# Will this change to a Trainium2 kernel pass its check?

The kernel runs 3 model parts in a row (persimmon, moonl, qwen317) on the 8 cores of one Trainium2 chip. It is written with Tile and Bass and kept as a source tree under src/, which a build step joins into one file. The check builds it, runs it in the instruction-level simulator with the race detector on, and compares the outputs with a reference. The source before the change passes.

## The change

~~~diff
--- a/src/common/fold.py
+++ b/src/common/fold.py
@@ -2,8 +2,8 @@
 from src.common.order import hold
 from src.common.tables import adder
 Op = mybir.AluOpType
-def fold(job, received, rows, width, banks, base, out, bias=None):
-    pe, dve, marks = job.pe, job.dve, []
+def fold(job, received, rows, width, banks, base, out, bias=None, first_row=0):
+    pe, dve, marks, part = job.pe, job.dve, [], slice(first_row, rows)
     job.touch(job.mem.table16)
     for n in range(width // 512):
         bank, cut = banks.next(), slice(512 * n, 512 * n + 512)
@@ -16,7 +16,7 @@
             last = pe.matmul(bank.f32[:rows, :], adder(job, j, rows), tile[:, cut], start=first, stop=ends)
         full = job.P.tick(last)
         hold(dve, full)
-        bank.free = job.V.tick(dve.tensor_tensor(out[:, cut], bank.f32[:rows, :], base[:, cut], Op.add))
+        bank.free = job.V.tick(dve.tensor_tensor(out[part, cut], bank.f32[part, :], base[part, cut], Op.add))
         marks.append(bank.free)
     return marks, full
 
--- a/src/common/products.py
+++ b/src/common/products.py
@@ -1,10 +1,10 @@
 from concourse import mybir
 from src.common.order import hold
 Act = mybir.ActivationFunctionType
-def partial_sums(job, banks, rows, blocks, weights, width, out, wait=(), tokens=128):
+def partial_sums(job, banks, rows, blocks, weights, chunks, out, wait=(), tokens=128):
     pe, marks = job.pe, []
     hold(pe, *wait)
-    for n in range(width // 512):
+    for n in chunks:
         bank, cut = banks.next(), slice(512 * n, 512 * n + 512)
         job.touch(bank.pair)
         hold(pe, bank.free)
--- a/src/moonl/mlp.py
+++ b/src/moonl/mlp.py
@@ -38,5 +38,5 @@
     job.touch(m.hid2T, m.wdn2)
     rows = lambda k: m.hid2T[:, k, tile, :]
     weights = lambda k, cut: m.wdn2[:, k, cut]
-    return partial_sums(job, banks, rows, HIDDEN_BLOCKS, weights, WIDTH, out, (wait, *job.wdn2_marks))
+    return partial_sums(job, banks, rows, HIDDEN_BLOCKS, weights, range(WIDTH // 512), out, (wait, *job.wdn2_marks))
 
--- a/src/persimmon/mlp.py
+++ b/src/persimmon/mlp.py
@@ -33,10 +33,10 @@
         self.ready = slot.free
         job.results.append(full)
         return full
-def down(job, tile, out, banks, wait):
+def down(job, tile, out, banks, wait, chunks=range(WIDTH // 512)):
     m = job.mem
     job.touch(m.hidT, m.wdn)
     rows = lambda k: m.hidT[:, k, tile, :]
     weights = lambda k, cut: m.wdn[:, k, cut]
-    return partial_sums(job, banks, rows, HIDDEN_BLOCKS, weights, WIDTH, out, wait)
+    return partial_sums(job, banks, rows, HIDDEN_BLOCKS, weights, chunks, out, wait)
 
--- a/src/persimmon/tail.py
+++ b/src/persimmon/tail.py
@@ -1,15 +1,15 @@
 from src.common.fold import fold
 from src.common.order import hold
-from src.persimmon.config import HALVES, TILES, WIDTH
-ROWS = 48
-def rows_out(job, half, banks):
-    m = job.mem
+from src.persimmon.config import TILES, WIDTH
+def rows_out(job, tiles, banks):
+    m, half = job.mem, tiles[0] // 3
     rows, res = getattr(m, f"rows{half}"), getattr(m, f"res{half}")
-    received = [getattr(m, f"recv{t}") for t in HALVES[half]]
+    received, first = [getattr(m, f"recv{t}") for t in tiles], tiles[0] % 3
     job.touch(res, m.ones, m.bias_rows)
     hold(job.pe, job.bias_row_marks[1], job.ones_ready)
     bias = m.ones[32:33, :], m.bias_rows[32:33, :]
-    marks, read = fold(job, list(enumerate(received)), ROWS, WIDTH, banks, res, rows, bias)
+    places = [(t % 3, r) for t, r in zip(tiles, received)]
+    marks, read = fold(job, places, 16 * (tiles[-1] % 3 + 1), WIDTH, banks, res, rows, bias, 16 * first)
     job.result([rows, *received], [*marks, read])
     return marks
 def pages(job):
--- a/src/qwen317/finish.py
+++ b/src/qwen317/finish.py
@@ -7,7 +7,7 @@
     job.touch(m.mixT3, m.wo3)
     rows = lambda g: m.mixT3[:].rearrange("p (b g) -> p b g", g=GROUP)[:, :, g]
     weights = lambda g, cut: m.wo3[:, g, cut]
-    copies, _ = partial_sums(job, banks, rows, GROUP, weights, WIDTH, out, (mixed, job.wo3_mark), SEQUENCES)
+    copies, _ = partial_sums(job, banks, rows, GROUP, weights, range(WIDTH // 512), out, (mixed, job.wo3_mark), SEQUENCES)
     job.result([m.y3], copies)
 def total(job, received, banks):
     m = job.mem
--- a/src/schedule.py
+++ b/src/schedule.py
@@ -86,7 +86,7 @@
     return getattr(job.mem, f"rows{half}")[: m_config.rows(half), : m_config.WIDTH]
 def enter_moonl(job, half):
     m = job.mem
-    job.tail_marks[half] = p_tail.rows_out(job, half, m.ring(6, 7))[-1:]
+    job.tail_marks[half] = p_tail.rows_out(job, m_config.HALVES[half], m.ring(6, 7))[-1:]
     return m_enter.norm(job, half, own_rows(job, half), job.tail_marks[half], m.entry_normed)
 def persimmon_down_moonl_entry(job):
     m, x = job.mem, job.exchange
@@ -96,7 +96,7 @@
     flips = (m.banks[4], m.banks[5])
     if True:
         banks = m.ring(0, 1, 2, 3)
-        for t in range(6):
+        for t in range(5):
             rows = sender(job)(t)
             with job.section():
                 if t == 3:
@@ -104,38 +104,43 @@
                     m_attention.silence_copy(job)
                 if t == 4:
                     normed = enter_moonl(job, 0)
-                copies, lowered = p_mlp.down(job, t, rows, banks, (job.up_ready, *job.wdn_marks))
+                copies, _ = p_mlp.down(job, t, rows, banks, (job.up_ready, *job.wdn_marks))
                 job.result([rows], copies)
             x.scatter(received[t][:], rows[:])
-            if t == 4:
-                with job.section():
-                    own, flipped = m_enter.flip(job, 0, m.entry_normed, normed, "moonl_g_a", flips)
-                x.gather(m.tokens0[:], own[:])
-        projection = m_project.Projection(job)
+        with job.section():
+            own, flipped = m_enter.flip(job, 0, m.entry_normed, normed, "moonl_g_a", flips)
+        x.gather(m.tokens0[:], own[:])
+        projection, rows = m_project.Projection(job), m.send2
+        job.wdn2_marks, job.kcache_marks = [None] * 2, [None] * 4
         with job.section():
             ready = m_enter.latent(job, 0, own, flipped, m.banks[6])
-            job.wdn2_marks, job.kcache_marks = [None] * 2, [None] * 4
+            first, _ = p_mlp.down(job, 5, rows, banks, (), range(2))
+            lat = m_enter.flip_latent(job, 0, ready, m.banks[7])
+            job.touch(rows)
+        x.gather(m.latent0[:], lat[:])
+        with job.section():
+            normed = enter_moonl(job, 1)
+            rest, lowered = p_mlp.down(job, 5, rows, banks, (), range(2, 4))
+            job.result([rows], [*first, *rest])
+            own, flipped = m_enter.flip(job, 1, m.entry_normed, normed, "moonl_g_a", flips)
             m_plan.load_down(job, 0, [lowered])
+        x.gather(m.tokens1[:], own[:])
+        x.scatter(received[5][:], rows[:])
+        with job.section():
             m_project.turn_tables(job, m.banks[4], [lowered])
-            lat = m_enter.flip_latent(job, 0, ready, m.banks[7])
-        x.gather(m.latent0[:], lat[:])
-        with job.section():
-            normed = enter_moonl(job, 1)
+            ready = m_enter.latent(job, 1, own, flipped, m.banks[6])
             asked = projection.queries(0)
             job.result([m.tokens0], [asked])
             m_plan.load_down(job, 1, [asked])
-            own, flipped = m_enter.flip(job, 1, m.entry_normed, normed, "moonl_g_a", flips)
-        x.gather(m.tokens1[:], own[:])
+            lat = m_enter.flip_latent(job, 1, ready, m.banks[7])
+        x.gather(m.latent1[:], lat[:])
+        attention = m_attention.begin(job, projection.marks)
+        steps = attention.tiles(range(5), sender(job))
         with job.section():
             projection.arrange(0)
             q_plan.load_keys(job, (0, 1), [projection.keys_values(0)])
-        attention = m_attention.begin(job, projection.marks)
-        steps = attention.tiles(range(5), sender(job))
-        with job.section():
-            ready = m_enter.latent(job, 1, own, flipped, m.banks[6])
             advance(steps, 4)
-            lat = m_enter.flip_latent(job, 1, ready, m.banks[7])
-        x.gather(m.latent1[:], lat[:])
+            p_tail.rows_out(job, (5,), m.ring(0, 1, 7))
         with job.section():
             advance(steps, 2)
             projection.banks, projection.swap_banks = m.ring(0, 1, 7), m.ring(4)
~~~

## Review

The diff moves the tail of tile 5 in persimmon_down_moonl_entry so that the rows_out called by enter_moonl for half 1 comes before the scatter of tile 5, while a separate rows_out for tile 5 alone comes after it. This look from the hunk in src/schedule.py asks what order the changed function has before the diff.

~~~text
$ cat -n src/schedule.py | sed -n '76,155p'
76	            p_middle.flip_half(job, 1, normed, (m.banks[4], m.banks[5]))
77	        x.gather(m.gathered1[:], m.flipped1[:])
78	        with job.section():
79	            up.blocks(0, range(4, 8))
80	        with job.section():
81	            raised = up.blocks(1, range(8))
82	            m_plan.load_gate_up(job, [raised])
83	            m_plan.load_attention(job, [raised])
84	    job.up_ready = up.ready
85	def own_rows(job, half):
86	    return getattr(job.mem, f"rows{half}")[: m_config.rows(half), : m_config.WIDTH]
87	def enter_moonl(job, half):
88	    m = job.mem
89	    job.tail_marks[half] = p_tail.rows_out(job, half, m.ring(6, 7))[-1:]
90	    return m_enter.norm(job, half, own_rows(job, half), job.tail_marks[half], m.entry_normed)
91	def persimmon_down_moonl_entry(job):
92	    m, x = job.mem, job.exchange
93	    received = numbered(m, "recv", range(6))
94	    gathers = [m.tokens0, m.tokens1, m.latent0, m.latent1]
95	    job.tail_marks, job.normed2_read, job.latn_read = [None, None], None, None
96	    flips = (m.banks[4], m.banks[5])
97	    if True:
98	        banks = m.ring(0, 1, 2, 3)
99	        for t in range(6):
100	            rows = sender(job)(t)
101	            with job.section():
102	                if t == 3:
103	                    m_project.widen_angles(job)
104	                    m_attention.silence_copy(job)
105	                if t == 4:
106	                    normed = enter_moonl(job, 0)
107	                copies, lowered = p_mlp.down(job, t, rows, banks, (job.up_ready, *job.wdn_marks))
108	                job.result([rows], copies)
109	            x.scatter(received[t][:], rows[:])
110	            if t == 4:
111	                with job.section():
112	                    own, flipped = m_enter.flip(job, 0, m.entry_normed, normed, "moonl_g_a", flips)
113	                x.gather(m.tokens0[:], own[:])
114	        projection = m_project.Projection(job)
115	        with job.section():
116	            ready = m_enter.latent(job, 0, own, flipped, m.banks[6])
117	            job.wdn2_marks, job.kcache_marks = [None] * 2, [None] * 4
118	            m_plan.load_down(job, 0, [lowered])
119	            m_project.turn_tables(job, m.banks[4], [lowered])
120	            lat = m_enter.flip_latent(job, 0, ready, m.banks[7])
121	        x.gather(m.latent0[:], lat[:])
122	        with job.section():
123	            normed = enter_moonl(job, 1)
124	            asked = projection.queries(0)
125	            job.result([m.tokens0], [asked])
126	            m_plan.load_down(job, 1, [asked])
127	            own, flipped = m_enter.flip(job, 1, m.entry_normed, normed, "moonl_g_a", flips)
128	        x.gather(m.tokens1[:], own[:])
129	        with job.section():
130	            projection.arrange(0)
131	            q_plan.load_keys(job, (0, 1), [projection.keys_values(0)])
132	        attention = m_attention.begin(job, projection.marks)
133	        steps = attention.tiles(range(5), sender(job))
134	        with job.section():
135	            ready = m_enter.latent(job, 1, own, flipped, m.banks[6])
136	            advance(steps, 4)
137	            lat = m_enter.flip_latent(job, 1, ready, m.banks[7])
138	        x.gather(m.latent1[:], lat[:])
139	        with job.section():
140	            advance(steps, 2)
141	            projection.banks, projection.swap_banks = m.ring(0, 1, 7), m.ring(4)
142	            asked = projection.queries(1)
143	            job.result([m.tokens1], [asked])
144	            projection.arrange(1)
145	            full = projection.keys_values(1)
146	            q_plan.load_keys(job, (2, 3), [asked])
147	            q_plan.load_small(job, [asked])
148	    return attention, steps, full
149	def moonl_attention(job, attention, steps, projected):
150	    m, x = job.mem, job.exchange
151	    received = numbered(m, "recv", range(5))
152	    narrow = lambda t: t[:, : m_config.WIDTH]
153	    if True:
154	        for t in range(5):
155	            with job.section():
~~~

The lines show the old order: rows_out for half 1 after the scatter of tile 5, then attention.tiles(range(5), sender(job)). The hazards are send2, recv5, rows1 and res1, which are held longer. This look, from names in the hunk, asks where these tiles are placed and who uses them.

~~~text
$ grep -rnE 'send[0-9]|sender|recv5|"recv|rows1|res1|\bwdn\b|wdn2\b|rows\{|res\{|send\{|recv\{|HALVES|def rows' src
src/moonl/config.py:5:HALVES = ((0, 1, 2), (3, 4))
src/moonl/config.py:8:def rows(half):
src/moonl/config.py:9:    return 16 * len(HALVES[half])
src/moonl/tail.py:3:from src.moonl.config import HALVES, WIDTH, rows
src/moonl/tail.py:4:def rows_out(job, half, banks, only=None):
src/moonl/tail.py:6:    out, res = getattr(m, f"yrows{half}"), getattr(m, f"res2{half}")
src/moonl/tail.py:7:    tiles = [t for t in HALVES[half] if only in (None, t)]
src/moonl/tail.py:8:    received = [getattr(m, f"recv{t}") for t in tiles]
src/moonl/tail.py:9:    places = [(t - HALVES[half][0], r[:, :WIDTH]) for t, r in zip(tiles, received)]
src/moonl/tail.py:15:    return [(getattr(m, f"leaf{t}"), getattr(m, f"yrows{t // 3}")[16 * (t % 3) : 16 * (t % 3) + 16, :]) for t in tiles]
src/moonl/mlp.py:4:from src.moonl.config import BLOCKS, HALVES, HIDDEN_BLOCKS, WIDTH
src/moonl/mlp.py:13:        tokens, tiles = getattr(m, f"tokens{half}"), HALVES[half]
src/moonl/mlp.py:38:    job.touch(m.hid2T, m.wdn2)
src/moonl/mlp.py:40:    weights = lambda k, cut: m.wdn2[:, k, cut]
src/moonl/project.py:4:from src.moonl.config import BLOCKS, HALVES, HEADS, LATENT_BLOCKS, PLAIN, SCALE, TILES
src/moonl/project.py:32:        job, pe, width = self.job, self.job.pe, 128 * len(HALVES[half])
src/moonl/project.py:40:        for t in HALVES[half]:
src/moonl/project.py:44:        tokens, tiles = getattr(m, f"tokens{half}"), HALVES[half]
src/moonl/project.py:76:        job, m, dve, tiles = self.job, self.job.mem, self.job.dve, HALVES[half]
src/moonl/project.py:87:        job, m, pe, dve, act, tiles = self.job, self.job.mem, self.job.pe, self.job.dve, self.job.act, HALVES[half]
src/moonl/plan.py:28:    put("wdn2", (128, 4, 1536), BF16, 139264, (7, 10))
src/moonl/plan.py:54:    put("yrows1", (32, 1536), BF16, 177152, (10, 11))
src/moonl/plan.py:98:    job.touch(m.wdn2)
src/moonl/plan.py:100:    job.wdn2_marks[part] = job.stream.load(m.wdn2[:, ks, :], w[:, ks, :], after)
src/moonl/middle.py:3:from src.moonl.config import HALVES, WIDTH, rows
src/moonl/middle.py:7:    x, res = getattr(m, f"rows{half}"), getattr(m, f"res2{half}")
src/moonl/middle.py:8:    received = [getattr(m, f"recv{t}") for t in HALVES[half]]
src/schedule.py:24:def sender(job):
src/schedule.py:25:    return lambda tile: getattr(job.mem, f"send{tile % 3}")
src/schedule.py:40:        steps = p_attention.begin(job).tiles(range(6), sender(job))
src/schedule.py:57:    received = numbered(m, "recv", range(6))
src/schedule.py:86:    return getattr(job.mem, f"rows{half}")[: m_config.rows(half), : m_config.WIDTH]
src/schedule.py:93:    received = numbered(m, "recv", range(6))
src/schedule.py:100:            rows = sender(job)(t)
src/schedule.py:133:        steps = attention.tiles(range(5), sender(job))
src/schedule.py:151:    received = numbered(m, "recv", range(5))
src/schedule.py:193:    received = numbered(m, "recv", range(6))
src/schedule.py:198:            rows = sender(job)(t)
src/schedule.py:206:    x.stack_rows(narrow(received[5]), m.yrows1[16:32, :])
src/schedule.py:209:        normed = q_enter.pick(job, m.recv5, q_banks)
(65 lines in all)
~~~

The output ended at 40 of 65 lines; it shows sender picking send{tile % 3} and wdn2 placed at 139264 by src/moonl/plan.py line 28, but not the placement of rows1, res1 or wdn. This read around line 28 asks which offsets and periods the moonl tiles hold.

~~~text
$ cat -n src/moonl/plan.py | sed -n '1,80p'
1	import concourse.bass as bass
2	import numpy as np
3	from src.common import attend
4	from src.common.arena import BF16, F32
5	EIGHT, FOUR = ("core_a", "core_b", "hbm"), ("core_a", "core_b")
6	SHARDS = {
7	    "moonl_w_q": (None, FOUR),
8	    "moonl_w_lift": (None, FOUR),
9	    "moonl_w_o": (FOUR, None),
10	    "moonl_w_gate": (None, EIGHT),
11	    "moonl_w_up": (None, EIGHT),
12	    "moonl_w_down": (EIGHT, None),
13	}
14	VECTORS = [f"moonl_{n}" for n in ("g_a", "g_c", "g_m")]
15	def place(mem):
16	    put = mem.place
17	    put("tokens0", (128, 8, 12, 48), BF16, 24576, (5, 9))
18	    put("tokens1", (128, 8, 12, 32), BF16, 33792, (5, 9))
19	    put("latent0", (128, 8, 4, 48), BF16, 39936, (5, 7))
20	    put("latent1", (128, 8, 4, 32), BF16, 43008, (5, 7))
21	    put("v2", (128, 5, 256), BF16, 45056, (7, 8))
22	    put("krT", (128, 5, 128), BF16, 47616, (7, 8))
23	    put("wq2", (128, 12, 384), BF16, 49152, (1, 7))
24	    put("wkv", (128, 12, 448), BF16, 58368, (1, 7))
25	    put("wlift", (128, 3, 512), BF16, 69120, (1, 7))
26	    put("wgu", (128, 12, 1024), BF16, 73728, (5, 9))
27	    put("wo2", (128, 2, 1536), BF16, 98304, (5, 8))
28	    put("wdn2", (128, 4, 1536), BF16, 139264, (7, 10))
29	    put("qnT", (128, 2, 5, 128), BF16, 151552, (7, 8))
30	    put("knT", (128, 2, 5, 128), BF16, 154112, (7, 8))
31	    put("hid2T", (128, 4, 5, 128), BF16, 151552, (9, 10))
32	    put("res20", (48, 1536), F32, 156672, (8, 11))
33	    put("res21", (32, 1536), F32, 164864, (8, 11))
34	    attend.place(mem, "m_", 173056, (8, 8))
35	    put("own0", (128, 12, 48), BF16, 193536, (5, 10))
36	    put("ownlat0", (128, 4, 48), BF16, 194688, (5, 10))
37	    put("own1", (128, 12, 32), BF16, 195072, (5, 10))
38	    put("ownlat1", (128, 4, 32), BF16, 195840, (5, 10))
39	    put("entry_normed", (48, 1536), BF16, 156672, (6, 7))
40	    put("middle_normed", (48, 1536), BF16, 130048, (8, 9))
41	    put("lat32", (48, 128), F32, 104448, (5, 7))
42	    put("latn", (48, 512), BF16, 104960, (5, 7))
43	    put("room3", (128, 8), F32, 210816, (5, 11))
44	    put("own_angles", (48, 2, 2, 32), BF16, 210848, (1, 7))
45	    put("angles2", (128, 2, 5, 32), BF16, 211104, (1, 7))
46	    put("odd_flag", (128, 1), F32, 211744, (0, 8))
47	    put("qrT", (128, 5, 128), BF16, 122880, (7, 8))
48	    put("wide_angles", (128, 2, 5, 128), BF16, 176896, (5, 7))
49	    put("latp", (128, 3, 5, 128), BF16, 173056, (7, 7))
50	    put("qt", (128, 384), F32, 135424, (7, 7))
51	    put("qx", (128, 384), F32, 136960, (7, 7))
52	    put("qraw", (128, 384), BF16, 138496, (7, 7))
53	    put("yrows0", (48, 1536), BF16, 103424, (10, 11))
54	    put("yrows1", (32, 1536), BF16, 177152, (10, 11))
55	    for t in range(5):
56	        put(f"leaf{t}", (128, 1536), BF16, 90112 + 3072 * (t - 3) if t > 2 else 139264 + 3072 * t, (10, 11) if t > 2 else (11, 11))
57	    for i in range(2):
58	        put(f"turn2_{i}", (128, 5, 128), F32, 124160 + 2560 * i, (7, 7))
59	        put(f"silu{i}", (128, 384), F32, 134144 + 1536 * i, (9, 9))
60	def load_projections(job, after):
61	    m, ins, load = job.mem, job.ins, job.stream.load
62	    job.touch(m.wq2, m.wkv, m.wlift, m.angles2, m.own_angles, m.odd_flag)
63	    odd = job.rank % 2
64	    by_block = lambda name: ins[f"moonl_{name}"].rearrange("(k p) c -> p k c", p=128)
65	    job.wkv_mark = load(m.wkv[:], by_block("w_kv"), after)
66	    job.wq2_marks = []
67	    for h in range(2):
68	        for first, width, at in ((0, 128, 128 * h), (128, 64, 256 + 64 * h)):
69	            src = by_block("w_q")[:, :, bass.ds(odd * 192 + (192 * h + first), width)]
70	            job.wq2_marks.append(load(m.wq2[:, :, at : at + width], src, after))
71	    job.wlift_mark = load(m.wlift[:], by_block("w_lift")[:, :, bass.ds(odd * 256, 512)], after)
72	    job.angle2_marks = []
73	    for j, n in enumerate(("cos", "sin")):
74	        src = ins[f"moonl_{n}"]
75	        job.angle2_marks.append(load(m.angles2[:, j], src.rearrange("(t p) c -> p t c", p=128)))
76	        for t in range(5):
77	            half, at = t // 3, 16 * (t % 3)
78	            own = src[bass.ds(job.rank * 16 + 128 * t, 16), :]
79	            job.angle2_marks.append(load(m.own_angles[at : at + 16, half, j, :], own))
80	    flags = job.nc.inline_tensor(np.repeat(np.array([[1.0], [0.0]], np.float32), 128, axis=1), name="odd_flags")
~~~

From the same truncated output: the persimmon side of the memory plan was cut off. This search for the put calls asks which file and lines place wdn, hidT, rows, res, send and recv, with which offsets and periods.

~~~text
$ grep -rnE 'put\(|def put|def period|def enter_phase|begin_phase' src/persimmon
src/persimmon/plan.py:13:    put("first0", (128, 8, 16, 48), BF16, 0, (0, 0))
src/persimmon/plan.py:14:    put("first1", (128, 8, 16, 48), BF16, 12288, (0, 0))
src/persimmon/plan.py:15:    put("gathered0", (128, 8, 16, 48), BF16, 24576, (1, 4))
src/persimmon/plan.py:16:    put("gathered1", (128, 8, 16, 48), BF16, 36864, (1, 4))
src/persimmon/plan.py:17:    put("hT", (128, 16, 768), BF16, 24576, (0, 0))
src/persimmon/plan.py:19:        put(f"recv{i}", (128, 2048), BF16, 4096 * i, (1, 11))
src/persimmon/plan.py:20:    put("wqkv", (128, 3, 16, 256), BF16, 49152, (0, 0))
src/persimmon/plan.py:21:    put("wup", (128, 16, 1024), BF16, 73728, (0, 4))
src/persimmon/plan.py:22:    put("wdn", (128, 8, 2048), BF16, 106496, (0, 6))
src/persimmon/plan.py:23:    put("wo", (128, 2, 2048), BF16, 139264, (0, 2))
src/persimmon/plan.py:24:    put("qkT", (128, 4, 768), BF16, 147456, (1, 2))
src/persimmon/plan.py:25:    put("v", (128, 6, 256), BF16, 153600, (0, 2))
src/persimmon/plan.py:26:    put("hidT", (128, 8, 6, 128), BF16, 139264, (3, 6))
src/persimmon/plan.py:28:        put(f"qk{i}", (128, 8, 64), F32, 156672 + 2048 * i, (0, 0))
src/persimmon/plan.py:29:        put(f"turned{i}", (128, 8, 64), F32, 160768 + 2048 * i, (0, 0))
src/persimmon/plan.py:30:        put(f"squares{i}", (128, 8, 64), F32, 164864 + 2048 * i, (0, 0))
src/persimmon/plan.py:31:        put(f"crossed{i}", (128, 8, 32), F32, 168960 + 1024 * i, (0, 0))
src/persimmon/plan.py:32:        put(f"qkr{i}", (128, 512), BF16, 171008 + 1024 * i, (0, 0))
src/persimmon/plan.py:33:        put(f"qk_sums{i}", (128, 16), F32, 192256 + 64 * i, (0, 0))
src/persimmon/plan.py:34:    put("turn_a", (128, 6, 2, 64), F32, 186112, (0, 0))
src/persimmon/plan.py:35:    put("turn_b", (128, 6, 2, 32), F32, 189184, (0, 0))
src/persimmon/plan.py:36:    put("angles", (128, 2, 6, 16), BF16, 177792, (0, 0))
src/persimmon/plan.py:37:    put("head_gain", (128, 2, 64), F32, 183744, (0, 0))
src/persimmon/plan.py:38:    put("small_rows", (1, 896), BF16, 184256, (0, 0))
src/persimmon/plan.py:39:    put("norm_cols16", (128, 2, 16), BF16, 179968, (0, 0))
src/persimmon/plan.py:40:    put("norm_cols", (128, 2, 16), F32, 180032, (0, 0))
src/persimmon/plan.py:41:    put("qkv_bias", (128, 768), BF16, 190720, (0, 0))
src/persimmon/plan.py:42:    put("normed0", (48, 2048), BF16, 147456, (0, 0))
src/persimmon/plan.py:43:    put("normed1", (48, 2048), BF16, 173056, (0, 0))
src/persimmon/plan.py:44:    put("table32", (128, 560), F32, 181248, (0, 0))
src/persimmon/plan.py:45:    put("vec_rows", (128, 128), BF16, 183488, (0, 0))
src/persimmon/plan.py:46:    put("res0", (48, 2048), F32, 156672, (1, 5))
src/persimmon/plan.py:47:    put("res1", (48, 2048), F32, 164864, (1, 7))
src/persimmon/plan.py:49:        put(f"relu{i}", (128, 384), F32, 151552 + 1536 * i, (3, 4))
src/persimmon/plan.py:52:        put(f"send{i}", (128, 2048), BF16, 181248 + 4096 * i, (1, 10))
src/persimmon/plan.py:53:    put("flipped0", (128, 16, 48), BF16, 193536, (0, 4))
src/persimmon/plan.py:54:    put("flipped1", (128, 16, 48), BF16, 195072, (0, 4))
src/persimmon/plan.py:55:    put("rows0", (48, 2048), BF16, 196608, (0, 11))
src/persimmon/plan.py:56:    put("rows1", (48, 2048), BF16, 200704, (0, 11))
src/persimmon/plan.py:58:        put(f"page{t}", (128, 2048), BF16, 49152 + 4096 * t, (9, 9))
(47 lines in all)
~~~

The moonl lines show wdn2 at 139264, and src/persimmon/plan.py line 26 shows hidT at the same 139264; res1 runs to period 7. The hazards now are hidT against load_down, turn tables over wdn, send2, the banks and the exchange order. From calls in the hunk, this search asks where section, touch, result, scatter, gather, ring and hold are defined.

~~~text
$ grep -rnE 'def (section|touch|result|scatter|gather|ring|next|tick|hold|place|load|begin|advance|enter|latent|flip|flip_latent|norm|queries|arrange|keys_values|turn_tables|load_down|load_keys|tiles|stack_rows)\b|period' src
src/qwen317/plan.py:10:def place(mem):
src/qwen317/plan.py:39:def load_keys(job, parts, after):
src/qwen317/enter.py:29:def flip(job, normed, bank):
src/moonl/project.py:15:def turn_tables(job, bank, after):
src/moonl/project.py:42:    def queries(self, half):
src/moonl/project.py:75:    def arrange(self, half):
src/moonl/project.py:86:    def keys_values(self, half):
src/moonl/plan.py:15:def place(mem):
src/moonl/plan.py:96:def load_down(job, part, after):
src/moonl/enter.py:8:def norm(job, half, src, wait, normed):
src/moonl/enter.py:17:def flip(job, half, normed, ready, gain, banks):
src/moonl/enter.py:25:def latent(job, half, own, flipped, bank):
src/moonl/enter.py:48:def flip_latent(job, half, ready, flip_bank):
src/moonl/attention.py:35:def begin(job, marks):
src/common/arena.py:19:    def place(self, name, shape, dtype, at, phases):
src/common/arena.py:32:    def ring(self, *numbers):
src/common/stream.py:6:    def load(self, dst, src, after=()):
src/common/stream.py:17:    def load(self, dst, src):
src/common/order.py:8:    def tick(self, inst):
src/common/order.py:12:def hold(engine, *marks):
src/common/order.py:19:    def next(self):
src/common/exchange.py:19:    def scatter(self, dst, src):
src/common/exchange.py:21:    def gather(self, dst, src):
src/common/exchange.py:23:    def stack_rows(self, dst, src):
src/common/job.py:19:    def section(self):
src/common/job.py:27:    def touch(self, *tensors):
src/common/job.py:32:    def result(self, tensors, marks):
src/common/attend.py:7:def place(mem, prefix, at, phases):
src/common/attend.py:13:def advance(steps, n):
src/common/attend.py:35:    def tiles(self, tiles, send):
src/common/attend.py:78:    def flip(self, u):
src/persimmon/norm_in.py:33:def arrange(job, half):
src/persimmon/opening.py:25:    def norm(self, half):
src/persimmon/opening.py:36:    def arrange(self, half):
src/persimmon/opening.py:46:    def begin(self, t):
src/persimmon/opening.py:50:    def flip(self, t, bank):
src/persimmon/plan.py:11:def place(mem):
src/persimmon/attention.py:25:def begin(job):
src/persimmon/rotate.py:48:    def begin(self, t, full, qk_bank, v_bank):
src/persimmon/rotate.py:82:    def flip(self, t, s, bank):
(42 lines in all)
~~~

The search pointed to src/common/job.py lines 19 to 32 for section, touch and result, and to order.py, arena.py and exchange.py for the rest. The send2 section touches rows after its first copies, so this read asks what a section, a touch and a result do to waits and releases of a tile.

~~~text
$ cat -n src/common/job.py | sed -n '1,60p'
1	from contextlib import contextmanager
2	from src.common.arena import Arena
3	from src.common.exchange import Exchange
4	from src.common.order import Clock, hold
5	from src.common.stream import Stream
6	class Job:
7	    def __init__(self, tc, ins, outs):
8	        self.tc, self.nc, self.ins, self.outs = tc, tc.nc, ins, outs
9	        nc = tc.nc
10	        self.pe, self.dve, self.act, self.pool, self.sp = nc.tensor, nc.vector, nc.scalar, nc.gpsimd, nc.sync
11	        self.P, self.V, self.A, self.G = (Clock(tc, f"{n}_count") for n in ("pe", "dve", "act", "pool"))
12	        self.mem = Arena(nc)
13	        self.early, self.late = tc.alloc_semaphore("section_open"), tc.alloc_semaphore("section_result")
14	        self.stream = Stream(self, depth=12)
15	        self.exchange = Exchange(self)
16	        self.rank, self.rank_on_act = self.sp.partition_id(), self.act.partition_id()
17	        self.done, self.results = None, []
18	    @contextmanager
19	    def section(self):
20	        self.done, self.results = {(self.early, 1): [], (self.late, 1): []}, []
21	        with self.tc.tile_critical(done=self.done):
22	            self.pe.nop().then_inc(self.early, 1)
23	            yield
24	            hold(self.pool, *self.results)
25	            self.pool.nop().then_inc(self.late, 1)
26	        self.done = None
27	    def touch(self, *tensors):
28	        listed = self.done[self.early, 1]
29	        for t in tensors:
30	            if all(t.name != x.name for x in listed):
31	                listed.append(t[:])
32	    def result(self, tensors, marks):
33	        self.done[self.late, 1] += [t[:] for t in tensors]
34	        self.results += marks
~~~

The lines show touched tensors released by a PE count at section open and results by the pool after held marks; Tile's own waits are not shown. The diff runs enter_moonl for half 1 earlier and latent before queries(0). This read of src/moonl/enter.py, found by the search, asks what norm, flip, latent and flip_latent hold and write.

~~~text
$ cat -n src/moonl/enter.py | sed -n '1,60p'
1	from concourse import mybir
2	from src.common.flip import flip_rows
3	from src.common.norms import inverse_root
4	from src.common.order import hold
5	from src.common.tables import column
6	from src.moonl.config import BLOCKS, EPS, LATENT, LATENT_BLOCKS, WIDTH, rows
7	Op, Act = mybir.AluOpType, mybir.ActivationFunctionType
8	def norm(job, half, src, wait, normed):
9	    m, n = job.mem, rows(half)
10	    room = m.room3
11	    job.touch(normed, room)
12	    hold(job.act, *wait, job.normed2_read)
13	    squared = job.A.tick(job.act.activation(normed[:n, :], src, Act.Square, accum_out=room[:n, 0:1]))
14	    scaled = inverse_root(job, room[:n, 1:2], room[:n, 0:1], 1.0 / WIDTH, EPS, squared)
15	    hold(job.dve, scaled)
16	    return job.V.tick(job.dve.tensor_scalar(normed[:n, :], src, room[:n, 1:2], None, Op.mult))
17	def flip(job, half, normed, ready, gain, banks):
18	    m, n = job.mem, rows(half)
19	    out = getattr(m, f"own{half}")
20	    job.touch(normed, m.vec_cols)
21	    block = lambda k: normed[:n, 128 * k : 128 * k + 128]
22	    marks, job.normed2_read = flip_rows(job, block, n, BLOCKS, banks, out, lambda k: column(job, gain, k), None, (ready,))
23	    job.result([out], marks)
24	    return out, marks
25	def latent(job, half, own, flipped, bank):
26	    m, n, pe, act, dve = job.mem, rows(half), job.pe, job.act, job.dve
27	    lat, room, spin = m.latn, m.room3, m.lat32
28	    job.touch(own, m.wkv, lat, room, spin, m.own_angles, bank.pair)
29	    hold(pe, *flipped, job.wkv_mark, bank.free)
30	    for k in range(BLOCKS):
31	        last = pe.matmul(bank.f32[:n, :448], own[:, k, :], m.wkv[:, k, :], start=k == 0, stop=k == BLOCKS - 1)
32	    full = job.P.tick(last)
33	    hold(act, full, job.latn_read)
34	    squared = job.A.tick(act.activation(lat[:n, :LATENT], bank.f32[:n, :LATENT], Act.Square, accum_out=room[:n, 2:3]))
35	    scaled = inverse_root(job, room[:n, 3:4], room[:n, 2:3], 1.0 / LATENT, EPS, squared)
36	    hold(dve, scaled, *job.angle2_marks)
37	    dve.tensor_scalar(lat[:n, :LATENT], bank.f32[:n, :LATENT], room[:n, 3:4], None, Op.mult)
38	    cos, sin = m.own_angles[:n, half, 0, :], m.own_angles[:n, half, 1, :]
39	    lo, hi = bank.f32[:n, LATENT : LATENT + 32], bank.f32[:n, LATENT + 32 : LATENT + 64]
40	    for i, (a, b) in enumerate(((lo, cos), (hi, sin), (hi, cos), (lo, sin))):
41	        bank.free = job.V.tick(dve.tensor_tensor(spin[:n, 32 * i : 32 * i + 32], a, b, Op.mult))
42	    hold(dve, bank.free)
43	    for copy in range(2):
44	        at = LATENT + 64 * copy
45	        dve.tensor_tensor(lat[:n, at : at + 32], spin[:n, 0:32], spin[:n, 32:64], Op.subtract)
46	        ready = job.V.tick(dve.tensor_tensor(lat[:n, at + 32 : at + 64], spin[:n, 64:96], spin[:n, 96:128], Op.add))
47	    return ready
48	def flip_latent(job, half, ready, flip_bank):
49	    m, n, pe, act = job.mem, rows(half), job.pe, job.act
50	    out, lat = getattr(m, f"ownlat{half}"), m.latn
51	    job.touch(lat, m.table16, m.vec_cols, flip_bank.pair)
52	    hold(pe, ready, flip_bank.free)
53	    for k in range(LATENT_BLOCKS + 1):
54	        piece = flip_bank.b16[:, n * k : n * k + n]
55	        last = pe.transpose(piece, lat[:n, 128 * k : 128 * k + 128], job.ident[:n, :n])
56	    job.latn_read = job.P.tick(last)
57	    hold(act, job.latn_read)
58	    for k in range(LATENT_BLOCKS):
59	        act.activation(out[:, k, :], flip_bank.b16[:, n * k : n * k + n], Act.Copy, scale=column(job, "moonl_g_c", k))
60	    flip_bank.free = job.A.tick(act.activation(out[:, 3, :], flip_bank.b16[:, 3 * n : 4 * n], Act.Copy))
~~~

Lines 12, 29, 33 and 52 show norm held on tail_marks and normed2_read, latent on flipped, bank.free and latn_read, flip_latent on ready and bank.free. So both halves are ordered there. The diff puts begin ahead of arrange(0): this read of src/moonl/project.py asks what turn_tables and queries hold, and what marks are.

~~~text
$ cat -n src/moonl/project.py | sed -n '12,91p'
12	            dst = m.wide_angles[:, j, :, 32 * part : 32 * part + 32]
13	            sign = -1.0 if j == 1 and part % 2 == 0 else 1.0
14	            job.widened = job.G.tick(pool.tensor_scalar(dst, m.angles2[:, j], sign, None, Op.mult))
15	def turn_tables(job, bank, after):
16	    m, pe, act = job.mem, job.pe, job.act
17	    job.touch(m.turn2_0, m.turn2_1, m.wide_angles, m.table16, bank.pair)
18	    for j, table in enumerate((m.turn2_0, m.turn2_1)):
19	        hold(pe, job.widened, bank.free)
20	        for t in range(TILES):
21	            last = pe.transpose(bank.b16[:, 128 * t : 128 * t + 128], m.wide_angles[:, j, t, :], job.ident)
22	        hold(act, job.P.tick(last), *after)
23	        src = bank.b16[:, : 128 * TILES].rearrange("p (t i) -> p t i", t=TILES)
24	        bank.free = job.turn2_ready = job.A.tick(act.activation(table[:], src, Act.Copy, scale=SCALE))
25	class Projection:
26	    def __init__(self, job):
27	        m = job.mem
28	        self.job, self.banks, self.swap_banks = job, m.ring(0, 1, 2, 3), m.ring(4, 5)
29	        self.marks = {n: [None] * TILES for n in ("qn", "qr", "kn", "kr", "v")}
30	        self.turned = self.moved = None
31	    def columns(self, half, weights, blocks, source):
32	        job, pe, width = self.job, self.job.pe, 128 * len(HALVES[half])
33	        bank = self.banks.next()
34	        job.touch(bank.pair)
35	        hold(pe, bank.free)
36	        for k in range(blocks):
37	            last = pe.matmul(bank.f32[:, :width], weights(k), source(k), start=k == 0, stop=k == blocks - 1)
38	        return bank, job.P.tick(last)
39	    def note(self, name, half, mark):
40	        for t in HALVES[half]:
41	            self.marks[name][t] = mark
42	    def queries(self, half):
43	        job, m, pe, dve, act, V = self.job, self.job.mem, self.job.pe, self.job.dve, self.job.act, self.job.V
44	        tokens, tiles = getattr(m, f"tokens{half}"), HALVES[half]
45	        width, part = 128 * len(tiles), slice(tiles[0], tiles[-1] + 1)
46	        source = lambda k: tokens[:, :, k, :]
47	        by_core = lambda ap: ap.rearrange("p (r t i) -> p r t i", r=8, t=len(tiles))
48	        by_tile = lambda ap: ap.rearrange("p t (r i) -> p r t i", r=8)
49	        job.touch(m.wq2, m.qnT, m.qrT, m.table16, m.turn2_0, m.turn2_1, m.qraw, m.qt, m.qx)
50	        hold(pe, *job.wq2_marks)
51	        raw = m.qraw[:, :width]
52	        bank, full = self.columns(half, lambda k: m.wq2[:, k, 256:], BLOCKS, source)
53	        hold(act, full, self.turned)
54	        dst = by_tile(raw.rearrange("p (t c) -> p t c", t=len(tiles)))
55	        bank.free = copied = job.A.tick(act.activation(dst, by_core(bank.f32[:, :width]), Act.Copy))
56	        for h in range(HEADS):
57	            bank, full = self.columns(half, lambda k: m.wq2[:, k, PLAIN * h : PLAIN * h + PLAIN], BLOCKS, source)
58	            hold(act, full)
59	            dst = by_tile(m.qnT[:, h, part, :])
60	            bank.free = job.A.tick(act.activation(dst, by_core(bank.f32[:, :width]), Act.Copy, scale=SCALE))
61	            self.note("qn", half, bank.free)
62	        swapped = self.swap_banks.next()
63	        job.touch(swapped.pair)
64	        hold(pe, copied, swapped.free)
65	        done = job.P.tick(pe.matmul(swapped.f32[:, :width], swap(job), raw, start=True, stop=True))
66	        flat = lambda t: t[:, part, :].rearrange("p t c -> p (t c)")
67	        hold(dve, copied, job.turn2_ready)
68	        dve.tensor_tensor(m.qt[:, :width], raw, flat(m.turn2_0), Op.mult)
69	        hold(dve, done)
70	        swapped.free = V.tick(dve.tensor_tensor(m.qx[:, :width], swapped.f32[:, :width], flat(m.turn2_1), Op.mult))
71	        hold(dve, swapped.free)
72	        self.turned = V.tick(dve.tensor_tensor(flat(m.qrT), m.qt[:, :width], m.qx[:, :width], Op.add))
73	        self.note("qr", half, self.turned)
74	        return full
75	    def arrange(self, half):
76	        job, m, dve, tiles = self.job, self.job.mem, self.job.dve, HALVES[half]
77	        latent, part = getattr(m, f"latent{half}"), slice(tiles[0], tiles[-1] + 1)
78	        job.touch(m.krT, m.latp)
79	        by_tile = lambda ap: ap.rearrange("p t (r i) -> p r t i", r=8)
80	        for k in range(LATENT_BLOCKS + 1):
81	            dst = m.latp[:, k, part, :] if k < LATENT_BLOCKS else m.krT[:, part, :]
82	            moved = dve.tensor_copy(by_tile(dst), latent[:, :, k, :].rearrange("p r (t i) -> p r t i", i=16))
83	        self.moved = job.V.tick(moved)
84	        self.note("kr", half, self.moved)
85	        job.result([latent], [self.moved])
86	    def keys_values(self, half):
87	        job, m, pe, dve, act, tiles = self.job, self.job.mem, self.job.pe, self.job.dve, self.job.act, HALVES[half]
88	        part, width = slice(tiles[0], tiles[-1] + 1), 128 * len(tiles)
89	        job.touch(m.wlift, m.knT, m.v2, m.latp)
90	        hold(pe, job.wlift_mark, self.moved)
91	        source = lambda k: m.latp[:, k, part, :].rearrange("p t c -> p (t c)")
~~~

turn_tables holds job.widened, bank.free and lowered; queries holds job.turn2_ready; marks is a dict of lists filled later, those of qn, qr, kn and kr by note (lines 29 and 39 to 41). Begin's use of it is still open. rows_out of tile 5 now follows load_keys: this search asks where ones, bias_rows, the key cache and attention tiles lie, and who calls the changed functions.

~~~text
$ grep -rnE '"(ones|bias_rows|table16)"|put\(.*cache|place\(|put\(f?"k|partial_sums\(|rows_out\(|\bROWS\b|\bTILES\b.*for|tail_marks|bias_row_marks|ones_ready|m\.(ones|bias_rows)|kcache_marks|stream.load\(m.k|return last|return marks, |lowered' src
src/qwen317/config.py:2:ROWS, HEAD, PAST, PAST_BLOCKS = 32, 128, 512, 4
src/qwen317/project.py:4:from src.qwen317.config import BLOCKS, EPS, HEAD, ROWS
src/qwen317/project.py:10:    out = bank.f32[:ROWS, :]
src/qwen317/project.py:33:    spread = m.stats3[:, 4:6].unsqueeze(2).broadcast_to([ROWS, 2, HEAD])
src/qwen317/plan.py:10:def place(mem):
src/qwen317/plan.py:12:    put("kcache", (128, 16, 512), BF16, 106496, (7, 11))
src/qwen317/plan.py:15:    put("vcache", (128, 16, 4, 128), BF16, 73728, (10, 11))
src/qwen317/plan.py:44:        job.kcache_marks[i] = job.stream.load(m.kcache[:, 4 * i : 4 * i + 4, :], src[:, 4 * i : 4 * i + 4], after)
src/qwen317/finish.py:10:    copies, _ = partial_sums(job, banks, rows, GROUP, weights, WIDTH, out, (mixed, job.wo3_mark), SEQUENCES)
src/qwen317/prepare.py:11:        hold(pe, bank.free, job.kcache_marks[pair // 2])
src/qwen317/attend.py:5:from src.qwen317.config import GROUP, HEAD, PAST, PAST_BLOCKS, ROWS, SEQUENCES
src/qwen317/attend.py:16:    flipped = job.P.tick(pe.transpose(flip_bank.b16[:, :ROWS], m.qkr3[:, 0, :], job.ident[:ROWS, :ROWS]))
src/qwen317/attend.py:18:    flip_bank.free = job.V.tick(spread(job, m.spread_q[:], flip_bank.b16[:, :ROWS]))
src/qwen317/attend.py:25:        last = pe.matmul(bank.f32[:ROWS, :], m.spread_q[:, b, :], m.kcache[:, b, :], start=b == 0, stop=b == SEQUENCES - 1)
src/qwen317/attend.py:32:    last = V.tick(dve.tensor_reduce(s(7), bank.f32[:ROWS, :], AX.X, Op.max))
src/qwen317/attend.py:36:    bank.free = job.A.tick(act.activation(m.p3[:], bank.f32[:ROWS, :], Act.Exp, bias=s(8), accum_out=s(9)))
src/qwen317/attend.py:49:        piece = flip_bank.b16[:, ROWS * j : ROWS * j + ROWS]
src/qwen317/attend.py:50:        last = pe.transpose(piece, m.p3[:, 128 * j : 128 * j + 128], job.ident[:ROWS, :ROWS])
src/qwen317/attend.py:54:        flip_bank.free = V.tick(spread(job, m.spread_p[:, j], flip_bank.b16[:, ROWS * j : ROWS * j + ROWS]))
src/qwen317/attend.py:56:    out = bank.f32[:ROWS, :HEAD]
src/qwen317/attend.py:67:    flipped = job.P.tick(pe.transpose(flip_bank.b16[:, :ROWS], m.mixr3[:], job.ident[:ROWS, :ROWS]))
src/qwen317/attend.py:69:    flip_bank.free = V.tick(dve.tensor_copy(m.mixT3[:], flip_bank.b16[:, :ROWS]))
src/moonl/tail.py:4:def rows_out(job, half, banks, only=None):
src/moonl/mlp.py:41:    return partial_sums(job, banks, rows, HIDDEN_BLOCKS, weights, WIDTH, out, (wait, *job.wdn2_marks))
src/moonl/project.py:29:        self.marks = {n: [None] * TILES for n in ("qn", "qr", "kn", "kr", "v")}
src/moonl/plan.py:15:def place(mem):
src/moonl/plan.py:22:    put("krT", (128, 5, 128), BF16, 47616, (7, 8))
src/moonl/plan.py:30:    put("knT", (128, 2, 5, 128), BF16, 154112, (7, 8))
src/moonl/plan.py:34:    attend.place(mem, "m_", 173056, (8, 8))
src/moonl/attention.py:25:    def mix_place(self, head):
src/moonl/middle.py:10:    hold(job.dve, *job.tail_marks[half])
src/schedule.py:89:    job.tail_marks[half] = p_tail.rows_out(job, half, m.ring(6, 7))[-1:]
src/schedule.py:90:    return m_enter.norm(job, half, own_rows(job, half), job.tail_marks[half], m.entry_normed)
src/schedule.py:95:    job.tail_marks, job.normed2_read, job.latn_read = [None, None], None, None
src/schedule.py:107:                copies, lowered = p_mlp.down(job, t, rows, banks, (job.up_ready, *job.wdn_marks))
src/schedule.py:117:            job.wdn2_marks, job.kcache_marks = [None] * 2, [None] * 4
src/schedule.py:118:            m_plan.load_down(job, 0, [lowered])
src/schedule.py:119:            m_project.turn_tables(job, m.banks[4], [lowered])
src/schedule.py:205:        m_tail.rows_out(job, 1, m.ring(6, 7), only=4)
src/schedule.py:212:        m_tail.rows_out(job, 1, m.ring(6, 7))
(92 lines in all)
~~~

kcache lies at 106496 inside wdn and is loaded after keys_values(0); src/moonl/middle.py line 10 holds tail_marks. The placement of ones and bias_rows was cut off and begin stays open. The diff calls fold with place (2, recv5) alone: this search asks how fold sets start and what partial_sums returns.

~~~text
$ grep -rnE 'start=|first = |first, |ends|"ones"|"bias_rows"|return .*(marks|full)|collective|dram_tensor|self\.(turn|count|sem)|place\(|ring\(|bank.free\)|enumerate\(rec|if bias|mem\.banks|full = job.P.tick' src/common
src/common/flip.py:11:        hold(pe, bank.free)
src/common/flip.py:14:        full = job.P.tick(last)
src/common/flip.py:19:                last = job.act.activation(out[:, k, :], piece, Act.Identity, bias=bias(k) if bias else 0.0, scale=gain(k))
src/common/flip.py:20:            elif bias:
src/common/flip.py:25:        marks.append(bank.free)
src/common/flip.py:26:    return marks, full
src/common/products.py:10:        hold(pe, bank.free)
src/common/products.py:12:            last = pe.matmul(bank.f32[:tokens, :], rows(k), weights(k, cut), start=k == 0, stop=k == blocks - 1)
src/common/products.py:13:        full = job.P.tick(last)
src/common/products.py:20:        marks.append(bank.free)
src/common/products.py:21:    return marks, full
src/common/warm.py:5:        hold(job.pe, job.tables_ready, bank.free)
src/common/warm.py:7:            job.pe.matmul(bank.f32, job.ident, job.mem.table16[:, :512], start=True, stop=True)
src/common/arena.py:19:    def place(self, name, shape, dtype, at, phases):
src/common/arena.py:24:        for other, lo, hi, first, last in self.placed:
src/common/arena.py:32:    def ring(self, *numbers):
src/common/stream.py:4:        self.job, self.depth, self.count = job, depth, 0
src/common/stream.py:5:        self.sems = [job.tc.alloc_semaphore(f"load{i}") for i in range(depth)]
src/common/stream.py:7:        sp, lap, sem = self.job.sp, self.count // self.depth, self.sems[self.count % self.depth]
src/common/stream.py:12:        self.count += 1
src/common/stream.py:16:        self.engine, self.sem, self.count = engine, job.tc.alloc_semaphore(name), 0
src/common/stream.py:18:        self.engine.dma_start(dst, src).then_inc(self.sem, 16)
src/common/stream.py:19:        self.count += 1
src/common/stream.py:21:        return Mark(self.sem, 16 * self.count)
src/common/tables.py:30:    m, at, first = job.mem, 0, {}
src/common/tables.py:38:    job.vec_first, job.vec_count, job.vec_landed = first, at, batch.landed()
src/common/tables.py:42:    hold(job.pe, job.tables_ready, job.vec_landed, bank.free)
src/common/order.py:7:        self.sem, self.n = tc.alloc_semaphore(name), 0
src/common/order.py:9:        inst.then_inc(self.sem, 1)
src/common/order.py:11:        return Mark(self.sem, self.n)
src/common/fold.py:11:        hold(pe, bank.free)
src/common/fold.py:12:        if bias:
src/common/fold.py:13:            pe.matmul(bank.f32[:rows, :], bias[0][:, :rows], bias[1][:, cut], start=True, stop=False)
src/common/fold.py:14:        for at, (j, tile) in enumerate(received):
src/common/fold.py:15:            first, ends = not bias and at == 0, at == len(received) - 1
src/common/fold.py:16:            last = pe.matmul(bank.f32[:rows, :], adder(job, j, rows), tile[:, cut], start=first, stop=ends)
src/common/fold.py:17:        full = job.P.tick(last)
src/common/fold.py:20:        marks.append(bank.free)
src/common/fold.py:21:    return marks, full
src/common/exchange.py:10:    def block(self, buffers, sends):
(58 lines in all)
~~~

Lines 12 to 17 of src/common/fold.py show the bias matmul starting the sum, so place (2, recv5) alone starts cleanly, and products.py returns the last chunk's PE mark. The cut list left the exchange order, the attention banks and ones open: this search asks where ones and bias_rows lie and which rings attention takes.

~~~text
$ grep -rnE '"ones"|"bias_rows"|m\.ring\(|mem\.ring\(|prefix|collective|buffers' src
src/moonl/mlp.py:9:        self.job, self.banks = job, m.ring(0, 1, 2, 3)
src/moonl/project.py:28:        self.job, self.banks, self.swap_banks = job, m.ring(0, 1, 2, 3), m.ring(4, 5)
src/moonl/attention.py:6:    prefix, heads, chunks, chunks_a_step = "m_", HEADS, 3, 2
src/schedule.py:63:                    normed = p_middle.norm_rows(job, 0, own[0], m.ring(0, 1, 7))
src/schedule.py:74:            normed = p_middle.norm_rows(job, 1, own[1], m.ring(6, 7))
src/schedule.py:89:    job.tail_marks[half] = p_tail.rows_out(job, half, m.ring(6, 7))[-1:]
src/schedule.py:98:        banks = m.ring(0, 1, 2, 3)
src/schedule.py:141:            projection.banks, projection.swap_banks = m.ring(0, 1, 7), m.ring(4)
src/schedule.py:161:                    normed = m_middle.norm_rows(job, 0, m.ring(0, 1))
src/schedule.py:166:            q_prepare.flip_keys(job, range(8), m.ring(2, 3))
src/schedule.py:170:            normed = m_middle.norm_rows(job, 1, m.ring(0, 1))
src/schedule.py:171:            q_prepare.flip_keys(job, range(8, 16), m.ring(2, 3))
src/schedule.py:195:    banks, q_banks, flip_bank = m.ring(0, 1, 2, 3), m.ring(0, 1, 2, 3), m.banks[4]
src/schedule.py:205:        m_tail.rows_out(job, 1, m.ring(6, 7), only=4)
src/schedule.py:212:        m_tail.rows_out(job, 1, m.ring(6, 7))
src/schedule.py:217:        m_tail.rows_out(job, 0, m.ring(6, 7))
src/common/exchange.py:10:    def block(self, buffers, sends):
src/common/exchange.py:11:        with self.job.tc.collective(replica_groups=ALL, sems=sends, shared_outs=buffers) as self.call:
src/common/attend.py:7:def place(mem, prefix, at, phases):
src/common/attend.py:9:        mem.place(f"{prefix}probs{i}", (128, 768), BF16, at + 1536 * i, phases)
src/common/attend.py:10:        mem.place(f"{prefix}probsT{i}", (128, 768), BF16, at + 3072 + 1536 * i, phases)
src/common/attend.py:11:        mem.place(f"{prefix}mixT{i}", (128, 256), BF16, at + 6144 + 512 * i, phases)
src/common/attend.py:12:    mem.place(f"{prefix}soft_room", (128, 8), F32, at + 7168, phases)
src/common/attend.py:28:        self.flip_banks, self.mix_bank = m.ring(4, 5), m.banks[6]
src/common/attend.py:29:        self.out_banks, self.late_banks = m.ring(7), m.ring(7, 0, 1, 2, 3)
src/common/attend.py:30:        pair = lambda name: Ring([Slot(getattr(m, f"{view.prefix}{name}{i}")) for i in range(2)])
src/common/attend.py:32:        self.room = getattr(m, f"{view.prefix}soft_room")
src/persimmon/mlp.py:9:        self.job, self.banks = job, m.ring(0, 1, 2, 3)
src/persimmon/plan.py:61:    put("bias_rows", (33, 2048), BF16, 206432, (0, 7))
src/persimmon/plan.py:62:    put("ones", (33, 128), BF16, 211776, (0, 7))
src/persimmon/attention.py:4:    prefix, heads, chunks, chunks_a_step = "p_", HEADS, 4, 1
src/build.py:4:The walk starts at src/main.py. In the joined file each module's top-level names get the module's path as a prefix, so two
src/build.py:47:        self.prefix = "" if name == "src.main" else name.removeprefix("src.").replace(".", "_") + "__"
src/build.py:72:            return self.name, self.prefix + name
src/build.py:99:            if not scopes and self.prefix:
src/build.py:103:                        self.edits.append((a.lineno, a.col_offset, a.end_col_offset, f"{a.name} as {self.prefix}{short}"))
src/build.py:105:                        self.edits.append((a.lineno, a.col_offset, a.end_col_offset, f"{a.name}, {short} as {self.prefix}{short}"))
src/build.py:108:            self.edits.append((n.lineno, n.col_offset, n.end_col_offset, "global " + ", ".join(self.prefix + x for x in n.names)))
src/build.py:112:            self.edit(n.lineno, line.index(n.name.encode(), line.index(b"class " if isinstance(n, ast.ClassDef) else b"def ", n.col_offset) + 4), n.name, self.prefix + n.name)
~~~

bias_rows and ones run to period 7; src/common/attend.py lines 9 to 12 place m_ tiles from 173056, where res1 ends (164864 plus 8192); attention's flip_banks, mix_bank and out_banks take banks 4, 5, 6 and 7, and its late_banks also 0 to 3 (lines 28 and 29). The exchange order was not shown. rows_out of tile 5 takes banks 0, 1, 7: this read asks what attention leaves in them between steps.

~~~text
$ cat -n src/common/attend.py | sed -n '7,82p'
7	def place(mem, prefix, at, phases):
8	    for i in range(2):
9	        mem.place(f"{prefix}probs{i}", (128, 768), BF16, at + 1536 * i, phases)
10	        mem.place(f"{prefix}probsT{i}", (128, 768), BF16, at + 3072 + 1536 * i, phases)
11	        mem.place(f"{prefix}mixT{i}", (128, 256), BF16, at + 6144 + 512 * i, phases)
12	    mem.place(f"{prefix}soft_room", (128, 8), F32, at + 7168, phases)
13	def advance(steps, n):
14	    for _ in range(n):
15	        assert next(steps) is None
16	def finish(steps):
17	    while (done := next(steps)) is None:
18	        pass
19	    return done
20	class Unit:
21	    def __init__(self, tile, head):
22	        self.tile, self.head, self.keys = tile, head, 128 * (tile + 1)
23	class Attention:
24	    def __init__(self, job, view):
25	        m = job.mem
26	        self.job, self.view = job, view
27	        self.score_banks = Ring([m.banks[0:2], m.banks[2:4]])
28	        self.flip_banks, self.mix_bank = m.ring(4, 5), m.banks[6]
29	        self.out_banks, self.late_banks = m.ring(7), m.ring(7, 0, 1, 2, 3)
30	        pair = lambda name: Ring([Slot(getattr(m, f"{view.prefix}{name}{i}")) for i in range(2)])
31	        self.probs, self.flips, self.mixes = pair("probs"), pair("probsT"), pair("mixT")
32	        self.room = getattr(m, f"{view.prefix}soft_room")
33	        self.rooms = Ring([self.room[:, 2 * i : 2 * i + 2] for i in range(4)])
34	        self.chunks, self.copies = [], []
35	    def tiles(self, tiles, send):
36	        units = [Unit(t, h) for t in tiles for h in range(self.view.heads)]
37	        n = len(units)
38	        for i in range(-2, n + 1):
39	            keep(self.job, self.out_banks.items[0], self.view.fillers.get(i, 0))
40	            if i + 2 < n:
41	                self.scores(units[i + 2])
42	            if 0 <= i + 1 < n:
43	                self.soften(units[i + 1])
44	            if 0 <= i < n:
45	                self.flip(units[i])
46	            if i >= 1:
47	                self.mix(units[i - 1])
48	            done = [self.output(self.out_banks) for _ in range(min(self.view.chunks_a_step, len(self.chunks)))]
49	            if i >= 1 and units[i - 1].head == self.view.heads - 1:
50	                self.collect(units[i - 1], send(units[i - 1].tile))
51	            yield done[-1] if done else None
52	        while self.chunks:
53	            yield self.output(self.late_banks)
54	    def scores(self, u):
55	        job, pe = self.job, self.job.pe
56	        u.banks = self.score_banks.next()
57	        u.pair = u.banks[0].pair
58	        job.touch(u.pair, job.mem.table16, *self.view.operands[0])
59	        hold(pe, u.banks[0].free, u.banks[1].free, *self.view.score_marks(u.tile))
60	        for start in range(0, u.keys, 512):
61	            stop = min(start + 512, u.keys)
62	            terms = self.view.score_terms(u.head, u.tile, slice(start, stop))
63	            for j, (q, k) in enumerate(terms):
64	                ends = stop < u.keys and j == len(terms) - 1
65	                pe.matmul(u.pair[:, start:stop], q, k, start=j == 0, stop=ends)
66	        u.scored = job.P.tick(pe.matmul(u.pair[:, u.keys - 128 : u.keys], job.ident, job.causal, start=False, stop=True))
67	    def soften(self, u):
68	        job = self.job
69	        u.probs, room = self.probs.next(), self.rooms.next()
70	        top, u.total = room[:, 0:1], room[:, 1:2]
71	        job.touch(u.pair, self.room, u.probs.t)
72	        u.p, s = u.probs.t[:, : u.keys], u.pair[:, : u.keys]
73	        hold(job.dve, u.scored)
74	        maxed = job.V.tick(job.dve.tensor_reduce(top, s, AX.X, Op.max, negate=True))
75	        hold(job.act, maxed, u.probs.free)
76	        u.exped = job.A.tick(job.act.activation(u.p, s, Act.Exp, bias=top, accum_out=u.total))
77	        u.banks[0].free = u.banks[1].free = u.exped
78	    def flip(self, u):
79	        job, dve, pe = self.job, self.job.dve, self.job.pe
80	        hold(dve, u.exped)
81	        inverted = job.V.tick(dve.reciprocal(u.total, u.total))
82	        hold(dve, inverted)
~~~

Lines 13 to 15 and 35 to 77 of src/common/attend.py show that after four steps units 0 to 3 are scored and units 0 to 2 softened. Unit 3 stays in banks 2 and 3, and banks 0 and 1 carry the exp mark of unit 2. The exchange order, Tile's cross-section waits and bank 7's free in output are open. Does the changed kernel pass?

## Verdict

1. Tile 5's down product is split around the entry of half 1, and its fold runs after four attention steps.
2. hidT and wdn2 share 139264; turn tables and kcache lie in wdn. load_down still receives lowered, the last chunk's PE mark (products.py 13, 21); turn_tables holds it on ACT (project.py 22).
3. Half 1 in moonl is tiles 3 and 4, so norm reads rows1 rows 0 to 31; the late fold writes rows 32 to 47. The bias matmul starts that sum (fold.py 12 to 16).
4. res1 (164864 plus 8192) ends at 173056, where the m_ tiles begin. The late fold reads its rows 32 to 47; res21 has 32 rows.
5. norm, latent and flip_latent hold normed2_read, latn_read and bank.free (enter.py 12, 29, 33, 52).
6. The heaviest risk is banks 0, 1 and 7. Scores alternate 0-1 and 2-3. After four steps unit 3 pends in 2-3, and unit 2's exp mark frees 0-1 (attend.py 27, 35 to 77); fold holds bank.free (fold.py 11). Bank 7's copy in output was not read, so it is open; likely it sets the mark.
7. send2 is touched in the first section and a result of the second, which holds both sets of copies (job.py 24 to 34). Tile's waits and the exchange order stay open; a cycle is unlikely, since scatter 5 is issued before its fold.

Forecast: passes.

## The check

~~~text
tile_stack_persimmon_moonl_qwen317.py: 39 modules, 1830 lines
Relative error of output 0 in the simulator: 3.856e-03
Relative error of output 1 in the simulator: 5.331e-03
Relative error of output 2 in the simulator: 5.075e-03
1 passed
~~~

## What the pass rests on

The check passed on all three outputs. The mark lowered on load_down of part 0 now works inside the very section that still reads hidT, whose bytes wdn2 shares at 139264. This read of src/common/stream.py, named by the earlier search for load, asks what besides the after marks holds such a load back.

~~~text
$ cat -n src/common/stream.py | sed -n '1,21p'
1	from src.common.order import Mark, hold
2	class Stream:
3	    def __init__(self, job, depth):
4	        self.job, self.depth, self.count = job, depth, 0
5	        self.sems = [job.tc.alloc_semaphore(f"load{i}") for i in range(depth)]
6	    def load(self, dst, src, after=()):
7	        sp, lap, sem = self.job.sp, self.count // self.depth, self.sems[self.count % self.depth]
8	        if lap:
9	            sp.wait_ge(sem, 16 * lap)
10	        hold(sp, *after)
11	        sp.dma_start(dst, src).then_inc(sem, 16)
12	        self.count += 1
13	        return Mark(sem, 16 * lap + 16)
14	class Batch:
15	    def __init__(self, job, engine, name):
16	        self.engine, self.sem, self.count = engine, job.tc.alloc_semaphore(name), 0
17	    def load(self, dst, src):
18	        self.engine.dma_start(dst, src).then_inc(self.sem, 16)
19	        self.count += 1
20	    def landed(self):
21	        return Mark(self.sem, 16 * self.count)
~~~

Lines 7 to 13 show that besides the after marks the load waits for an earlier lap of the same semaphore, so lowered is what keeps it behind the hidT reads in that section. This search asks which library file raises the two kinds of failure, the read check's and the race detector's.

~~~text
$ grep -rnE 'potentially conflicting|RaceCondition|race_detect' lib/concourse
(library or docs, not printed)
~~~

The search pointed to race_detector.pyi lines 41 to 44 for the exception classes, but those lines do not decide which check meets the overlap first. Stream.load line 10 is where lowered is held. Without lowered on load_down of part 0, does the kernel fail, and with which kind of message?

wdn2 and hidT both start at 139264, and the change issues load_down of part 0 in the section whose PE matmuls still read hidT for the last chunks of tile 5. The mark lowered, held on the load queue by stream.py line 10, keeps the load's DMA write behind those reads. Without it the DMA may write over hidT while the matmuls are still to come, likely a data race, or a read of hidT bytes last written through wdn2 if that check comes first.

~~~diff
--- a/src/schedule.py
+++ b/src/schedule.py
@@ -123,7 +123,7 @@
             rest, lowered = p_mlp.down(job, 5, rows, banks, (), range(2, 4))
             job.result([rows], [*first, *rest])
             own, flipped = m_enter.flip(job, 1, m.entry_normed, normed, "moonl_g_a", flips)
-            m_plan.load_down(job, 0, [lowered])
+            m_plan.load_down(job, 0, [])
         x.gather(m.tokens1[:], own[:])
         x.scatter(received[5][:], rows[:])
         with job.section():
~~~

The build should succeed and the simulator should stop with a RaceCondition between the wdn2 DMA write and a PE read of hidT, or with the conflicting-bytes check on hidT; no deadlock is expected.

~~~text
tile_stack_persimmon_moonl_qwen317.py: 39 modules, 1830 lines
E   concourse.bass_interp.WorkerRaceCondition: Worker process crashed during simulation: 1 (exit code 1), 2 (exit code 1), 3 (exit code 1), 4 (exit code 1), 6 (exit code 1), 7 (exit code 1), 8 (exit code 1)
E   Worker 1 raised bass_rust.RaceCondition: Single-core race (core 0)
E   WRITE(timed_kernel/wdn2_182) without proper synchronization with prior op READ(timed_kernel/hidT_115) which is PE instruction #1031, but this WRITE is only synchronized with PE instructions through #1006. The current op is SDMA packets on HWDGE queue of SP (qSPDynamicHW) engines 0,1,2,3,4,5,6,7,8,9,10,11,12,13,14,15 (#47 on engine 0).
E   Prior Instruction I-3227 :  PE Matmult wait:S[dve_count]>=211 out=[dt.float32@pair1_set+512:[[1024, 128], [1, 512]]] in=[dt.bfloat16@timed_kernel/wdn_111_set+1536:[[16384, 128], [1, 512]], dt.bfloat16@timed_kernel/hidT_115_set+512:[[6144, 128], [1, 128]]] start_tensor_calc=True stop_tensor_calc=False tile_size=(128, 128) tile_position=(0, 0)  layer=timed_kernel
E   Current Instruction I-3469 :  SP DMACopy wait:S[DMAHOSTGEN0_88]>=32 out=[dt.bfloat16@timed_kernel/wdn2_182_set:[[6144, 128], [1536, 2], [1, 1536]]] in=[dt.bfloat16@moonl_w_down_set:[[1536, 128], [196608, 2], [1, 1536]]] queue=qSPDynamicHW mode=Copy oob_is_err=True cce_op=AluOpType.bypass single_packet=False ant_dge_precooked=True  update:S[load8]+=16 layer=timed_kernel
E   Prior READ AP: PhysicalAccessPattern(ap=[[6144, 128], [1, 128]], offset=512, dtype=dt.bfloat16, dynamic_ap_info=None, memref='timed_kernel/hidT_115', memsetref='timed_kernel/hidT_115_set', shape_register=None, bass_ap=None)
E   Current WRITE AP: PhysicalAccessPattern(ap=[[6144, 128], [1536, 2], [1, 1536]], offset=0, dtype=dt.bfloat16, dynamic_ap_info=None, memref='timed_kernel/wdn2_182', memsetref='timed_kernel/wdn2_182_set', shape_register=None, bass_ap=None)
E   Shadow view of prior READ:1244
E   Shadow view of current WRITE:1287
E   Prior Instruction Traceback:
E     File "test_sim_stack_persimmon_moonl_qwen317.py", line 1161, in test_tile_stack_persimmon_moonl_qwen317
E       _rtest()
E     File "test_sim_stack_persimmon_moonl_qwen317.py", line 867, in test_tile_stack_persimmon_moonl_qwen317
E       _ret = tile_stack_persimmon_moonl_qwen317_kernel(tc, ins, outs)
E     File "src/main.py:9, in tile_stack_persimmon_moonl_qwen317_kernel
E       schedule__run(common_job__Job(tc, ins, outs))
E     File "src/schedule.py:247, in schedule__run
E       gate_up = schedule__moonl_attention(job, *schedule__persimmon_down_moonl_entry(job))
E     File "src/schedule.py:107, in schedule__persimmon_down_moonl_entry
E       copies, _ = persimmon_mlp__down(job, t, rows, banks, (job.up_ready, *job.wdn_marks))
E     File "src/persimmon/mlp.py:41, in persimmon_mlp__down
E       return common_products__partial_sums(job, banks, rows, persimmon_config__HIDDEN_BLOCKS, weights, chunks, out, wait)
E     File "src/common/products.py:12, in common_products__partial_sums
E       last = pe.matmul(bank.f32[:tokens, :], rows(k), weights(k, cut), start=k == 0, stop=k == blocks - 1)
E   Current Instruction Traceback:
E     File "test_sim_stack_persimmon_moonl_qwen317.py", line 1161, in test_tile_stack_persimmon_moonl_qwen317
E       _rtest()
E     File "test_sim_stack_persimmon_moonl_qwen317.py", line 867, in test_tile_stack_persimmon_moonl_qwen317
E       _ret = tile_stack_persimmon_moonl_qwen317_kernel(tc, ins, outs)
E     File "src/main.py:9, in tile_stack_persimmon_moonl_qwen317_kernel
E       schedule__run(common_job__Job(tc, ins, outs))
E     File "src/schedule.py:247, in schedule__run
E       gate_up = schedule__moonl_attention(job, *schedule__persimmon_down_moonl_entry(job))
E     File "src/schedule.py:126, in schedule__persimmon_down_moonl_entry
E       moonl_plan__load_down(job, 0, [])
E     File "src/moonl/plan.py:100, in moonl_plan__load_down
E       job.wdn2_marks[part] = job.stream.load(m.wdn2[:, ks, :], w[:, ks, :], after)
E     File "src/common/stream.py:11, in load
E       sp.dma_start(dst, src).then_inc(sem, 16)
E   caused by RuntimeError: in instruction I-3469: OpDebugInfo(OpDebugInfoData { op_name: None, tensorizer_id: None, filename: Some("tile_stack_persimmon_moonl_qwen317.py"), lineno: Some(117), bass_funcname: Some("common_stream__Stream.load"), kernel_name: Some("test_tile_stack_persimmon_moonl_qwen317:timed_kernel"), 
E   (The other workers' errors are in this exception's `raised`, and on stderr.)
1 failed
~~~

## Why

In the version that passed, src/schedule.py hands lowered to load_down for part 0 of wdn2. That PE mark comes from the last chunk of tile 5's down product, and src/common/stream.py line 10 holds it on SP before the DMA. wdn2 and hidT both start at 139264. With lowered removed, RaceCondition named the wdn2 write against a PE matmul's read of hidT. That matmul traces to line 107, in the loop over tiles 0 to 4, so the report does not show a race with tile 5's own matmuls. The runs do not isolate the bank choice 0, 1, 7, the exchange order or the late fold. What held was the load of wdn2's part 0 over hidT's bytes waiting for the last down matmul's PE mark; what failed was that load without the mark.

Read before the verdict: src/schedule.py:76-155, src/moonl/plan.py:1-80, src/common/job.py:1-60, src/moonl/enter.py:1-60, src/moonl/project.py:12-91, src/common/attend.py:7-82.
